# Will this change to a Trainium2 kernel pass its check?

The kernel runs 3 model parts in a row (unet, mamba780, pythia1b) on the 8 cores of one Trainium2 chip. It is written with Tile and Bass and kept as a source tree under src/, which a build step joins into one file. The check builds it, runs it in the instruction-level simulator with the race detector on, and compares the outputs with a reference. The source before the change passes.

## The change

~~~diff
--- a/src/common/arena.py
+++ b/src/common/arena.py
@@ -1,7 +1,7 @@
 from contextlib import contextmanager
 from src.common.kernel import BF, F32, P
 BASE, END = 16512, 229344
-SIZES = dict(CONST=8192, UW=33280, UG=23040, UA=19968, MO=9216, PK=49152, MA=27648, MW=28928, YT=7680, SPARE=5600)
+SIZES = dict(CONST=8192, UW=33280, UG=23040, UA=19968, MO=9216, PK=49152, MA=27648, MW=29568, YT=7680, SPARE=4960)
 START, _at = {}, BASE
 for _name, _size in SIZES.items():
     START[_name] = _at
--- /dev/null
+++ b/src/common/warm.py
@@ -0,0 +1,4 @@
+def warm(k, n, bank):
+    for _ in range(n):
+        k.pe.matmul(bank[:], k.sb["eye_bf"][:], k.sb["warm"][:])
+
--- a/src/mamba/config.py
+++ b/src/mamba/config.py
@@ -6,7 +6,7 @@
 CHUNKS = 10
 EXTRA = 4
 FOLD = ((0, 10, 128), (1, 11, 96), (8, 12, 16), (9, 13, 16))
-Z, U, BC, DT, WIDTH = 0, 384, 768, 1024, 1030
+Z, U, BC, DT, DT_END, WIDTH = 0, 384, 768, 1024, 1030, 1056
 EPS = 1e-5
 MASK = -(2.0**100)
 EIGHT = ("core_a", "core_b", "hbm")
--- a/src/mamba/prep.py
+++ b/src/mamba/prep.py
@@ -2,7 +2,7 @@
 from src.common.consts import repeat_table, second_table
 from src.common.kernel import ALU, BF
 from src.common.stream import RING, TURN, ring
-from src.mamba.config import FOLD, MASK
+from src.mamba.config import DT_END, FOLD, MASK
 from src.mamba.plan import L_BC, L_BCX, L_DT, L_DTX, L_U, L_UX, L_Z, L_ZX, vectors
 NVEC = 13
 def columns_begin(k):
@@ -56,11 +56,12 @@
     for i in (L_Z, L_ZX, L_U, L_UX, L_BC, L_BCX, L_DT, L_DTX):
         v.wait_ge(ring(k, i), TURN * (i // RING + 1))
     for ch in range(10):
-        v.tensor_scalar(s["win"][:, ch], s["win"][:, ch], s["gcol"][:, ch : ch + 1], None, ALU.mult).then_inc(k.sem("mp.w"), 1)
+        w = s["win"][:, ch, 0:DT_END]
+        v.tensor_scalar(w, w, s["gcol"][:, ch : ch + 1], None, ALU.mult).then_inc(k.sem("mp.w"), 1)
 def repeats(k):
     s, v = k.sb, k.dve
     v.wait_ge(k.sem("mp.w"), 10)
     for ch, x, rows in FOLD:
-        w = s["win"][0:rows, ch]
-        v.scalar_tensor_tensor(w, s["win"][0:rows, x], s["gcol"][0:rows, x : x + 1], w, ALU.mult, ALU.add).then_inc(k.sem("mp.w"), 1)
+        w = s["win"][0:rows, ch, 0:DT_END]
+        v.scalar_tensor_tensor(w, s["win"][0:rows, x, 0:DT_END], s["gcol"][0:rows, x : x + 1], w, ALU.mult, ALU.add).then_inc(k.sem("mp.w"), 1)
 
--- a/src/mamba/proj.py
+++ b/src/mamba/proj.py
@@ -1,5 +1,5 @@
 from src.common.exchange import arrival
-from src.mamba.config import CHUNKS, DT, MINE, WIDTH, Z
+from src.mamba.config import CHUNKS, DT, DT_END, MINE, Z
 from src.mamba.norm import GATHER
 def begin(k):
     for piece, value in (("A", 48), ("F", 96), ("B", 48)):
@@ -10,7 +10,7 @@
     s, pe = k.sb, k.pe
     for i in range(3):
         for ch in range(CHUNKS):
-            mm = pe.matmul(bank[:, 6 * i : 6 * i + 6], s["yT"][:, ch, 128 * i : 128 * i + 128], s["win"][:, ch, DT:WIDTH], start=(ch == 0), stop=(ch == 9))
+            mm = pe.matmul(bank[:, 6 * i : 6 * i + 6], s["yT"][:, ch, 128 * i : 128 * i + 128], s["win"][:, ch, DT:DT_END], start=(ch == 0), stop=(ch == 9))
     mm.then_inc(k.sem("mj.pe"), 1)
 def channels(k, bank, first):
     for ch in range(CHUNKS):
--- a/src/pythia/plan.py
+++ b/src/pythia/plan.py
@@ -8,7 +8,7 @@
 PLAN += pack("MA", 0, [("kp", (P, TOK, HEAD), BF)])
 PLAN += pack("UW", 0, [("wup", (P, CHUNKS, 128 * UP), BF)])
 PLAN += [("wdown", (P, UP, 2048), BF, "MW", 0), ("pwo", (P, 2, 2048), BF, "MW", 32768)]
-PLAN += pack("SPARE", 4352, [("prow", (NROWS, 128), BF), ("pcol", (P, NROWS), F32), ("rot", (64, 64), BF)])
+PLAN += pack("SPARE", 3712, [("prow", (NROWS, 128), BF), ("pcol", (P, NROWS), F32), ("rot", (64, 64), BF)])
 PLAN += pack("UA", 2560, [("xrow", (TOK, 128 * OWN), BF)])
 PLAN += pack("UA", 6400, [
     ("xh", (TOK, 128 * OWN), BF), ("xT", (P, CHUNKS, TOK), BF), ("ha", (P, CHUNKS, TOK), BF), ("hm", (P, CHUNKS, TOK), BF), ("pgain", (P, 4, CHUNKS, TOK), BF),
--- a/src/schedule.py
+++ b/src/schedule.py
@@ -1,6 +1,7 @@
 from src.common import arena, stream
 from src.common.exchange import PIECES, arrival, on_rank0_wait, sends_done
 from src.common.kernel import BF
+from src.common.warm import warm
 from src.common.tables import EXP, GELU, SILU, load_table
 from src.mamba import conv as m_conv, decay, gate, norm, output as m_output, plan as mamba, prep, proj, ssd
 from src.pythia import attention as p_attention, ffn, norm as p_norm, output as p_output, plan as pythia, prep as p_prep, qkv as p_qkv
@@ -17,24 +18,25 @@
     load.vectors(k)
     k.act.wait_ge(arrival(k, 0, "B"), 16)
     prep.dmas(k)
+    warm(k, 12, k.ps[7])
     conv.convolve1(k)
     after_gather(k, 0)
-    stream.issue(k, unet.L_C2, weights[unet.L_C2 : unet.EARLY])
-    stream.issue(k, pythia.L_KP, pythia.early(k))
+    stream.issue(k, unet.L_C2, weights[unet.L_C2 : unet.L_KS])
     conv.block2(k)
     prep.columns(k, k.ps[7])
     prep.diagonals(k)
     after_gather(k, 1)
-    stream.issue(k, unet.L_KS, weights[unet.EARLY :])
-    inputs = mamba.loads(k)
-    stream.issue(k, mamba.L_Z, inputs[0:2])
+    stream.issue(k, unet.L_KS, weights[unet.L_KS :])
+    stream.issue(k, pythia.L_KP, pythia.early(k))
+    warm(k, 12, k.ps[0])
     conv.convolve2(k)
     conv.block3(k)
     p_prep.dmas(k)
     after_gather(k, 2)
-    stream.issue(k, mamba.L_U, inputs[2:])
+    stream.issue(k, mamba.L_Z, mamba.loads(k))
     stream.issue(k, mamba.L_O, mamba.output_loads(k))
     stream.issue(k, pythia.L_K, pythia.resident(k, "k"))
+    warm(k, 14, k.ps[7])
     attention.run(k)
     conv.send(k, 3, "gB", 256)
     prep.gains(k)
@@ -42,66 +44,61 @@
     k.pe.wait_ge(k.sem("un.h"), 8)
     p_prep.columns(k, k.ps[5])
     p_prep.keys(k, (k.ps[0], k.ps[1]))
-    after_gather(k, 3)
-    stream.issue(k, pythia.L_Q, pythia.resident(k, "q"))
     output.project(k)
+    warm(k, 16, k.ps[7])
 def mamba_layer(k, y0):
     b = k.ps
     after_gather(k, 4)
-    stream.issue(k, pythia.L_V, pythia.resident(k, "vp"))
+    stream.issue(k, pythia.L_Q, pythia.resident(k, "qvp"))
     stream.issue(k, pythia.L_UP0, pythia.up(k, 0))
     stream.issue(k, pythia.L_UP1, pythia.up(k, 1))
     k.pe.wait_ge(k.sem("pk.ac"), 6)
     output.turn_rows(k)
     norm.squares(k)
     proj.begin(k)
-    got = output.send_rows(k, y0)
     proj.dt(k, b[0])
+    norm.sums(k, b[7])
     proj.channels(k, b[3], 384)
-    norm.sums(k, b[7])
-    for x in range(2):
-        proj.channels(k, b[1 + x], 768 + 128 * x)
+    proj.channels(k, b[1], 768)
+    decay.steps(k, b[0])
+    decay.cumulate(k, b[0])
+    decay.fades(k, 0, b[7])
+    proj.channels(k, b[2], 896)
+    decay.fades(k, 1, b[0])
     norm.spread(k, b[6])
-    decay.steps(k, b[0])
     m_conv.pad(k)
-    m_conv.scale(k, 2)
-    decay.cumulate(k, b[0])
-    for x in range(2):
+    for x in (2, 0, 1):
         m_conv.scale(k, x)
-    for m in (1, 2):
-        proj.channels(k, b[3 + m], 384 + 128 * m)
-    decay.fades(k, 0, b[7])
+    proj.channels(k, b[4], 512)
+    decay.fades(k, 2, b[7])
+    proj.channels(k, b[5], 640)
+    decay.fades(k, 3, b[0])
+    for x in (3, 4):
+        m_conv.scale(k, x)
+    m_conv.taps(k, 0)
+    decay.fades(k, 4, b[7])
+    m_conv.taps(k, 1)
     proj.gate(k, b[6], 2, "mn.dv", 2)
     gate.copy_z(k, 2, b[6])
-    for x in (3, 4):
-        m_conv.scale(k, x)
-    decay.fades(k, 1, b[0])
-    m_conv.taps(k, 0)
-    m_conv.taps(k, 1)
-    proj.gate(k, b[6], 1, "mg.z", 1)
-    decay.fades(k, 2, b[7])
-    gate.copy_z(k, 1, b[6])
-    m_conv.taps(k, 2)
-    decay.fades(k, 3, b[0])
-    proj.gate(k, b[6], 0, "mg.z", 2)
-    gate.copy_z(k, 0, b[6])
-    decay.fades(k, 4, b[7])
-    m_conv.taps(k, 3)
-    m_conv.taps(k, 4)
+    got = output.send_rows(k, y0)
+    for x in (2, 3, 4):
+        m_conv.taps(k, x)
     load_table(k, SILU)
     for x in range(5):
         m_conv.activate(k, x)
+    ssd.link(k, b[7])
+    proj.gate(k, b[6], 1, "mg.z", 1)
+    gate.copy_z(k, 1, b[6])
+    ssd.turn(k)
+    ssd.values(k)
     k.pe.wait_ge(k.sem("mf.ac"), 16)
     m_output.residual24(k, b[0])
-    k.pe.wait_ge(k.sem("mg.z"), 3)
-    m_output.residual(k, b[6])
+    proj.gate(k, b[6], 0, "mg.z", 2)
+    gate.copy_z(k, 0, b[6])
+    m_output.residual(k, b[3])
     k.sp.wait_ge(k.sem("mo.xp"), 1)
     k.sp.wait_ge(k.sem("mj.pe"), 9)
-    weights = pythia.last(k)
-    stream.issue(k, pythia.L_PO, weights[0:2])
-    ssd.link(k, b[7])
-    ssd.turn(k)
-    ssd.values(k)
+    stream.issue(k, pythia.L_PO, pythia.last(k)[0:2])
     gate.silu(k, 2)
     ssd.states(k, b[7], b[0])
     for c in (1, 0):
--- a/src/unet/load.py
+++ b/src/unet/load.py
@@ -34,6 +34,7 @@
     v.memset(s["ones_bf"][:], 1.0)
     v.memset(s["inv64"][:], 1.0 / 64)
     v.memset(s["neghalf"][:], -0.5)
+    v.memset(s["warm"][:], 0.0)
     v.memset(s["vec"][:, ZERO, :], 0.0)
     for g in ("gA", "gB"):
         v.memset(s[g][:, :, COL - 1 : COL], 0.0)
--- a/src/unet/plan.py
+++ b/src/unet/plan.py
@@ -48,12 +48,13 @@
     ("rec0", (P, 512), F32, "UA", 14944),
     ("rec1", (P, 128), F32, "UA", 16992),
     ("inv64", (P, 128), BF, "CONST", 3072),
+    ("warm", (P, 512), BF, "MA", 26400),
     ("neghalf", (P, 128), F32, "CONST", 3456),
     ("pt", (P, 2, 4, 512), BF, "UG", 0),
     ("ptc", (P, 4, 512), BF, "MA", 12288),
     ("yT", (P, CHUNKS, 384), BF, "YT", 0),
 ]
-L_C1, L_C2, L_Q, L_QS, L_K, EARLY, L_KS, L_V, L_VS, L_O = 0, 3, 6, 7, 8, 9, 10, 11, 12, 13
+L_C1, L_C2, L_Q, L_QS, L_K, L_KS, L_V, L_VS, L_O, EARLY = 0, 3, 6, 7, 8, 9, 10, 11, 12, 13
 LOADS = 14
 def _rows(dst, src):
     by = src.rearrange("(r q) n -> r q n", q=160)
~~~

## Review

The change moves arena sizes, weight-load order, projection order and adds warm-up matmuls. This read asks how src/schedule.py orders the layers before the change, so that each moved line can be placed.

~~~text
$ cat -n src/schedule.py | sed -n '1,80p'
1	from src.common import arena, stream
2	from src.common.exchange import PIECES, arrival, on_rank0_wait, sends_done
3	from src.common.kernel import BF
4	from src.common.tables import EXP, GELU, SILU, load_table
5	from src.mamba import conv as m_conv, decay, gate, norm, output as m_output, plan as mamba, prep, proj, ssd
6	from src.pythia import attention as p_attention, ffn, norm as p_norm, output as p_output, plan as pythia, prep as p_prep, qkv as p_qkv
7	from src.unet import attention, conv, load, output, plan as unet
8	def after_gather(k, n):
9	    k.sp.wait_ge(arrival(k, n, "B"), 16 * (n // 2 + 1))
10	def unet_layer(k):
11	    load.dmas(k)
12	    weights = unet.loads(k)
13	    stream.issue(k, 0, weights[0 : unet.L_C2])
14	    load.turn(k)
15	    prep.columns_begin(k)
16	    conv.block1(k)
17	    load.vectors(k)
18	    k.act.wait_ge(arrival(k, 0, "B"), 16)
19	    prep.dmas(k)
20	    conv.convolve1(k)
21	    after_gather(k, 0)
22	    stream.issue(k, unet.L_C2, weights[unet.L_C2 : unet.EARLY])
23	    stream.issue(k, pythia.L_KP, pythia.early(k))
24	    conv.block2(k)
25	    prep.columns(k, k.ps[7])
26	    prep.diagonals(k)
27	    after_gather(k, 1)
28	    stream.issue(k, unet.L_KS, weights[unet.EARLY :])
29	    inputs = mamba.loads(k)
30	    stream.issue(k, mamba.L_Z, inputs[0:2])
31	    conv.convolve2(k)
32	    conv.block3(k)
33	    p_prep.dmas(k)
34	    after_gather(k, 2)
35	    stream.issue(k, mamba.L_U, inputs[2:])
36	    stream.issue(k, mamba.L_O, mamba.output_loads(k))
37	    stream.issue(k, pythia.L_K, pythia.resident(k, "k"))
38	    attention.run(k)
39	    conv.send(k, 3, "gB", 256)
40	    prep.gains(k)
41	    prep.repeats(k)
42	    k.pe.wait_ge(k.sem("un.h"), 8)
43	    p_prep.columns(k, k.ps[5])
44	    p_prep.keys(k, (k.ps[0], k.ps[1]))
45	    after_gather(k, 3)
46	    stream.issue(k, pythia.L_Q, pythia.resident(k, "q"))
47	    output.project(k)
48	def mamba_layer(k, y0):
49	    b = k.ps
50	    after_gather(k, 4)
51	    stream.issue(k, pythia.L_V, pythia.resident(k, "vp"))
52	    stream.issue(k, pythia.L_UP0, pythia.up(k, 0))
53	    stream.issue(k, pythia.L_UP1, pythia.up(k, 1))
54	    k.pe.wait_ge(k.sem("pk.ac"), 6)
55	    output.turn_rows(k)
56	    norm.squares(k)
57	    proj.begin(k)
58	    got = output.send_rows(k, y0)
59	    proj.dt(k, b[0])
60	    proj.channels(k, b[3], 384)
61	    norm.sums(k, b[7])
62	    for x in range(2):
63	        proj.channels(k, b[1 + x], 768 + 128 * x)
64	    norm.spread(k, b[6])
65	    decay.steps(k, b[0])
66	    m_conv.pad(k)
67	    m_conv.scale(k, 2)
68	    decay.cumulate(k, b[0])
69	    for x in range(2):
70	        m_conv.scale(k, x)
71	    for m in (1, 2):
72	        proj.channels(k, b[3 + m], 384 + 128 * m)
73	    decay.fades(k, 0, b[7])
74	    proj.gate(k, b[6], 2, "mn.dv", 2)
75	    gate.copy_z(k, 2, b[6])
76	    for x in (3, 4):
77	        m_conv.scale(k, x)
78	    decay.fades(k, 1, b[0])
79	    m_conv.taps(k, 0)
80	    m_conv.taps(k, 1)
~~~

Lines 1 to 80 showed that the unet layer issues loads in slices bounded by L_C2 and EARLY, and that after_gather holds the SP engine. This read asks which mamba tiles lie in MA, the region that the new warm tile uses, and in MW and SPARE.

~~~text
$ cat -n src/mamba/plan.py | sed -n '1,80p'
1	from concourse import bass
2	from src.common.arena import pack
3	from src.common.kernel import BF, F32, P
4	from src.mamba.config import BC, CHUNKS, DT, EXTRA, MINE, OUT, OUT_A, OUT_B, U, WIDTH, Z
5	from src.unet.plan import LOADS as UNET_LOADS
6	KC = CHUNKS + EXTRA
7	PLAN = pack("CONST", 4096, [("tri", (P, 128), F32), ("ones_f", (P, 128), F32), ("mask4", (P, 512), BF), ("mask_f", (P, 512), F32)])
8	PLAN += pack("MW", 0, [("win", (P, KC, WIDTH), BF)])
9	PLAN += pack("CONST", 1632, [("tri_bf", (P, 128), BF), ("dah", (P, 18), BF), ("dal", (P, 18), BF), ("gT24", (P, 3, 24), BF)])
10	PLAN += pack("MO", 0, [("wom", (P, 24, OUT), BF)])
11	PLAN += pack("UG", 0, [("G", (P, 24, 384), BF)])
12	PLAN += pack("UA", 6400, [
13	    ("E", (P, 18, 128), BF), ("vald", (P, 3, MINE), BF), ("vald2", (P, 2, MINE), BF), ("S1", (P, MINE), BF), ("S2", (P, MINE), BF),
14	    ("ysum", (P, 2, MINE), F32)])
15	PLAN += pack("UA", 19456, [("wcol", (P, 10), BF), ("sel", (P, 4, OUT_B), BF)])
16	PLAN += pack("UG", 18432, [
17	    ("link", (P, 384), BF), ("put2", (P, 2, 128), BF), ("y1a", (P, 3, OUT_A), BF), ("y1b", (P, 3, OUT_B), BF), ("xb", (P, 3, OUT_B), BF),
18	    ("G24", (P, 24, 24), BF), ("ssg24", (24, 8), F32), ("y24", (24, OUT), BF), ("x24", (24, OUT), BF)])
19	PLAN += pack("MA", 0, [("sq", (P, CHUNKS, 384), BF)])
20	PLAN += pack("MA", 0, [("sz", (P, 3, MINE), BF), ("mg", (P, 3, MINE), BF), ("gT", (P, 3, 384), BF), ("sqj", (P, MINE), BF)])
21	PLAN += pack("MA", 7680, [("Rb", (P, 384), F32), ("uS", (P, 5, 392), BF), ("valT", (P, 3, 384), BF), ("putT", (P, 384), BF), ("getT", (P, 384), BF)])
22	PLAN += pack("MA", 16992, [
23	    ("dg", (P, 20, 128), BF), ("dskip", (P, 3, 128), BF), ("mvrow", (17, 128), BF), ("trow", (4, 640), BF), ("brow3", (1, 18), BF),
24	    ("gcol", (P, 17), F32), ("tapc", (P, 20), F32), ("b18", (P, 18), F32), ("skc", (P, 3), F32), ("rst", (P, 3), F32),
25	    ("dx", (P, 18), F32), ("dl", (P, 18), F32), ("dt", (P, 18), F32), ("da", (P, 18), F32), ("na", (P, 6), F32), ("nrl", (P, 18), F32),
26	    ("tot", (P, 18), F32), ("er", (P, 18), F32), ("de", (P, 18), F32), ("et", (P, 18), F32), ("ssq", (P, 3), F32),
27	    ("ssg", (P, 8, 3), F32), ("rs", (P, 3), F32), ("rs24", (24, 1), F32), ("selx", (P, 4, OUT_B), F32)])
28	FIRST = UNET_LOADS
29	L_Z, L_ZX, L_U, L_UX, L_BC, L_BCX, L_DT, L_DTX, L_O = range(FIRST, FIRST + 9)
30	LOADS = FIRST + 9
31	def _rows(dst, src):
32	    by = src.rearrange("(r q) n -> r q n", q=160)
33	    return [(dst[:, 0:8], src.rearrange("(r q) n -> q r n", q=160)[0:128])] + [(dst[:, 8 + h], by[:, 128 + h : 160 : 2]) for h in range(2)]
34	def _extra(dst, src):
35	    last = src[1408:1440].rearrange("(c h) n -> c h n", h=2)
36	    return [(dst[:, 10], src[1280:1408]), (dst[0:96, 11], src[1440:1536]), (dst[0:16, 12:14], last)]
37	def loads(k):
38	    win, w = k.sb["win"], {x: k.ins[f"mamba780_w_{x}"] for x in ("z", "u", "dt")}
39	    mine = w["u"][:, bass.ds(k.rank(k.sp) * MINE, MINE)]
40	    out = []
41	    for at, n, src in ((Z, MINE, w["z"]), (U, MINE, mine), (BC, 256, w["u"][:, 3072:3328]), (DT, 6, w["dt"])):
42	        out += [_rows(win[:, :, at : at + n], src[0:1280]), _extra(win[:, :, at : at + n], src)]
43	    return out
44	def output_loads(k):
45	    w, rank = k.sb["wom"], k.rank(k.sp)
46	    by = k.ins["mamba780_w_o"].rearrange("(k p) n -> p k n", p=128)
47	    a, b = by[:, :, bass.ds(rank * OUT_A, OUT_A)], by[:, :, bass.ds(rank * OUT_B + 1280, OUT_B)]
48	    return [[(w[:, 0:12, 0:OUT_A], a[:, 0:12]), (w[:, 12:24, 0:OUT_A], a[:, 12:24]), (w[:, :, OUT_A:OUT], b)]]
49	def vectors(k):
50	    s, ins = k.sb, {x: k.ins[f"mamba780_{x}"] for x in ("g_a", "taps", "dt_bias", "a_log", "skip", "g_o")}
51	    g, r = ins["g_a"], s["mvrow"]
52	    by = g[0:1280].rearrange("(r q) -> r q", q=160)
53	    out = [(r[0:8, :], by[:, 0:128], False)]
54	    out += [(r[8 + h : 9 + h, :].rearrange("o (r c) -> o r c", r=8), by[:, 128 + h : 160 : 2].unsqueeze(0), True) for h in range(2)]
55	    out += [(r[10:11, :], g[1280:1408].unsqueeze(0), False), (r[11:12, 0:96], g[1440:1536].unsqueeze(0), False)]
56	    out += [(r[12 + h : 13 + h, 0:16], g[1408 + h : 1440 : 2].unsqueeze(0), True) for h in range(2)]
57	    out += [(r[14:17, :], ins["g_o"].rearrange("(m p) -> m p", p=128), False)]
58	    mine = ins["taps"][:, bass.ds(k.rank(k.act) * MINE, MINE)]
59	    out += [(s["trow"][:, 0:384], mine, False), (s["trow"][:, 384:640], ins["taps"][:, 3072:3328], False)]
60	    return out + [(s["brow3"][:, 6 * i : 6 * i + 6], ins[x].unsqueeze(0), False) for i, x in enumerate(("dt_bias", "a_log", "skip"))]
~~~

The diff changes SIZES of MW and SPARE by 640 bytes. This read asks how src/common/arena.py places and checks tiles, and whether YT or another region shifts with MW.

~~~text
$ cat -n src/common/arena.py | sed -n '1,60p'
1	from contextlib import contextmanager
2	from src.common.kernel import BF, F32, P
3	BASE, END = 16512, 229344
4	SIZES = dict(CONST=8192, UW=33280, UG=23040, UA=19968, MO=9216, PK=49152, MA=27648, MW=28928, YT=7680, SPARE=5600)
5	START, _at = {}, BASE
6	for _name, _size in SIZES.items():
7	    START[_name] = _at
8	    _at += _size
9	assert _at <= END, _at
10	def pack(region, byte, tensors):
11	    rows = []
12	    for name, shape, dtype in tensors:
13	        size = 2 if dtype == BF else 4
14	        for n in shape[1:]:
15	            size *= n
16	        rows.append((name, shape, dtype, region, byte))
17	        byte += (size + 31) // 32 * 32
18	    assert byte <= SIZES[region], (region, name, byte)
19	    return rows
20	def place(k, plan):
21	    for name, shape, dtype, region, byte in plan:
22	        k.sb[name] = k.nc.alloc_sbuf_tensor_at(name, list(shape), dtype, offset=START[region] + byte)
23	def banks(k):
24	    for i in range(8):
25	        k.ps[i] = k.nc.alloc_psum_tensor(f"bank{i}", [P, 512], F32)
26	@contextmanager
27	def section(k, name, dram=()):
28	    k.sb.touched, k.ps.touched, done = frozenset(), frozenset(), {}
29	    with k.tc.tile_critical(name=name, done=done):
30	        yield
31	        fins = {k.sem(f"{name}.{e}"): eng for e, eng in (("pe", k.pe), ("act", k.act), ("dve", k.dve), ("pool", k.pool), ("sp", k.sp))}
32	        tiles = [t[:] for t in (*(k.sb[n] for n in sorted(k.sb.touched)), *(k.ps[i] for i in sorted(k.ps.touched)), *dram)]
33	        for fin, eng in fins.items():
34	            eng.nop().then_inc(fin, 1)
35	            done[(fin, 1)] = tiles
~~~

The plans put warm at MA 26400 and a mamba pack from MA 16992 that ends in selx. This read asks what load.dmas and load.turn do with the new memset and which PE waits follow it.

~~~text
$ cat -n src/unet/load.py | sed -n '1,80p'
1	from concourse import bass
2	from src.common.kernel import ALU, BF
3	from src.common.tables import SILU, load_table
4	from src.common.consts import first_table
5	from src.unet.config import COL, POS, S1, TIME, VECTORS, ZERO
6	NV = len(VECTORS)
7	def dmas(k):
8	    s, ins, ld, lv = k.sb, k.ins, k.sem("in.x"), k.sem("in.v")
9	    table = k.nc.inline_tensor(first_table(), name="first_table")
10	    k.act.dma_start(out=s["eye"][:], in_=table[:, 0:128]).then_inc(ld, 16)
11	    k.pool.remote_dma_hostgen_rebase()
12	    k.sp.dma_start(out=s["xt"][:], in_=ins["unet_x"].rearrange("(i p) c -> p i c", p=128)).then_inc(ld, 16)
13	    k.sp.dma_start(out=s["groups_f"][:], in_=table[:, 128:640]).then_inc(k.sem("in.g"), 16)
14	    for i, name in enumerate(VECTORS):
15	        row = ins[f"unet_{name}"]
16	        row = row if name == "time" else row.unsqueeze(0)
17	        k.act.dma_start(out=s["vrow"][i : i + 1, :], in_=row).then_inc(k.sem("in.v1") if i < 2 else lv, 16)
18	    load_table(k, SILU)
19	    odd = k.rank(k.act) % 2
20	    for i, x in enumerate("qk"):
21	        row = ins[f"unet_b_{x}"].unsqueeze(0)
22	        k.act.dma_start(out=s["brow"][2 * i : 2 * i + 1, :], in_=row[:, bass.ds(odd * 192, 128)]).then_inc(lv, 16)
23	        for half in (0, 64):
24	            k.act.dma_start(out=s["brow"][2 * i + 1 : 2 * i + 2, half : half + 64], in_=row[:, 128:192]).then_inc(lv, 16)
25	    row = ins["unet_b_v"].unsqueeze(0)
26	    k.act.dma_start(out=s["brv"][:, 0:128], in_=row[:, bass.ds(odd * 192, 128)]).then_inc(lv, 16)
27	    k.act.dma_start(out=s["brv"][:, 128:160], in_=row[:, bass.ds(odd * 32 + 128, 32)]).then_inc(lv, 16)
28	def four(k, n):
29	    src = k.sb["vrow"][0:n, 128:160].unsqueeze(1).to_broadcast([n, 4, 32])
30	    return k.dve.tensor_copy(k.sb["vrow4"][0:n].rearrange("p (j c) -> p j c", j=4), src)
31	def turn(k):
32	    s, v, pe = k.sb, k.dve, k.pe
33	    ld, dv, tp = k.sem("in.x"), k.sem("in.dv"), k.sem("in.pe")
34	    v.memset(s["ones_bf"][:], 1.0)
35	    v.memset(s["inv64"][:], 1.0 / 64)
36	    v.memset(s["neghalf"][:], -0.5)
37	    v.memset(s["vec"][:, ZERO, :], 0.0)
38	    for g in ("gA", "gB"):
39	        v.memset(s[g][:, :, COL - 1 : COL], 0.0)
40	        v.memset(s[g][:, :, COL + POS : COL + POS + 1], 0.0)
41	    v.wait_ge(ld, 32)
42	    v.tensor_copy(s["eye_bf"][:], s["eye"][:]).then_inc(dv, 1)
43	    v.wait_ge(k.sem("in.v1"), 32)
44	    four(k, 2).then_inc(dv, 1)
45	    wide, fold, cols, eye = k.ps[0][:].bitcast(BF), k.ps[1][:].bitcast(BF), k.ps[2][:].bitcast(BF), s["eye_bf"]
46	    pe.wait_ge(dv, 1)
47	    for i in range(4):
48	        pe.transpose(wide[:, 128 * i : 128 * i + 128], s["xt"][:, i, 0:128], eye[:])
49	    for i in range(4):
50	        mm = pe.transpose(fold[32 * i : 32 * i + 32, 0:128], s["xt"][:, i, 128:160], eye[:], tile_position=(0, 32 * i))
51	    mm.then_inc(tp, 1)
52	    pe.wait_ge(dv, 2)
53	    pe.transpose(cols[:, 0:2], s["vrow"][0:2, 0:128], eye[0:2, 0:2])
54	    pe.transpose(cols[:, 16:18], s["vrow4"][0:2], eye[0:2, 0:2]).then_inc(tp, 1)
55	    v.wait_ge(tp, 2)
56	    for tile in range(2):
57	        v.tensor_copy(s["vec"][:, 0:2, tile], cols[:, 16 * tile : 16 * tile + 2]).then_inc(dv, 1)
58	    v.wait_ge(k.sem("in.g"), 16)
59	    v.tensor_copy(s["groups"][:], s["groups_f"][:]).then_inc(dv, 1)
60	def vectors(k):
61	    s, v, pe, dv, tp = k.sb, k.dve, k.pe, k.sem("in.dv"), k.sem("in.pe")
62	    cols, eye = k.ps[2][:].bitcast(BF), s["eye_bf"]
63	    v.wait_ge(k.sem("in.v"), 16 * (NV - 2 + 8))
64	    four(k, NV).then_inc(dv, 1)
65	    pe.wait_ge(dv, 6)
66	    pe.transpose(cols[:, 0:NV], s["vrow"][0:NV, 0:128], eye[0:NV, 0:NV])
67	    pe.transpose(cols[:, 16 : 16 + NV], s["vrow4"][0:NV], eye[0:NV, 0:NV])
68	    pe.transpose(cols[:, 32:36], s["brow"][:], eye[0:4, 0:4])
69	    pe.matmul(k.ps[3][:, 0:160], s["ones_bf"][0:1, :], s["brv"][:]).then_inc(tp, 1)
70	    v.wait_ge(tp, 3)
71	    for tile in range(2):
72	        v.tensor_copy(s["vec"][:, 2:NV, tile], cols[:, 16 * tile + 2 : 16 * tile + NV]).then_inc(dv, 1)
73	    v.tensor_copy(s["bcol"][:], cols[:, 32:36])
74	    v.tensor_copy(s["bvb"][:], k.ps[3][:, 0:160]).then_inc(dv, 1)
75	    v.wait_ge(dv, 9)
76	    v.tensor_scalar(s["bcol"][:, 0:2], s["bcol"][:, 0:2], 0.125, None, ALU.mult)
77	    v.tensor_tensor(s["vec"][:, S1], s["vec"][:, S1], s["vec"][:, TIME], ALU.add).then_inc(dv, 1)
~~~

The schedule showed prep.columns_begin, columns, diagonals, gains and repeats in the unet layer around the new warm lines. This read asks which engines and waits those parts use, and whether they write bytes near MA 26400.

~~~text
$ cat -n src/mamba/prep.py | sed -n '1,70p'
1	from concourse import bass
2	from src.common.consts import repeat_table, second_table
3	from src.common.kernel import ALU, BF
4	from src.common.stream import RING, TURN, ring
5	from src.mamba.config import FOLD, MASK
6	from src.mamba.plan import L_BC, L_BCX, L_DT, L_DTX, L_U, L_UX, L_Z, L_ZX, vectors
7	NVEC = 13
8	def columns_begin(k):
9	    k.dve.memset(k.sb["prow"][:], 0.0)
10	    k.dve.memset(k.sb["mvrow"][:], 0.0).then_inc(k.sem("mp.dv"), 1)
11	def dmas(k):
12	    ld = k.sem("mp.ld")
13	    table = k.nc.inline_tensor(second_table(MASK), name="second_table")
14	    pick = k.nc.inline_tensor(repeat_table().reshape(8 * 128, 128), name="repeat_table")
15	    k.act.wait_ge(k.sem("mp.dv"), 1)
16	    for dst, src, slow in vectors(k):
17	        k.act.dma_start(out=dst, in_=src, allow_slow_non_contiguous=slow).then_inc(ld, 16)
18	    k.act.dma_start(out=k.sb["tri"][:], in_=table[:, 0:128]).then_inc(ld, 16)
19	    k.act.dma_start(out=k.sb["ones_f"][:], in_=table[:, 128:256]).then_inc(ld, 16)
20	    k.act.dma_start(out=k.sb["mask_f"][:], in_=table[:, 256:768]).then_inc(ld, 16)
21	    mine = pick[bass.ds(k.rank(k.act) * 128, 128), :]
22	    k.act.dma_start(out=k.sb["selx"][:].rearrange("p i n -> p (i n)"), in_=mine).then_inc(ld, 16)
23	def columns(k, bank):
24	    s, pe, v, tp, dv = k.sb, k.pe, k.dve, k.sem("mp.pe"), k.sem("mp.dv")
25	    eye, b = s["eye_bf"], bank[:].bitcast(BF)
26	    pe.wait_ge(k.sem("mp.ld"), 16 * (NVEC + 4))
27	    pe.transpose(b[:, 0:17], s["mvrow"][:], eye[0:17, 0:17])
28	    for m in range(5):
29	        pe.transpose(b[:, 32 + 4 * m : 36 + 4 * m], s["trow"][:, 128 * m : 128 * m + 128], eye[0:4, 0:4])
30	    pe.matmul(bank[:, 64:82], s["ones_bf"][0:1, :], s["brow3"][:]).then_inc(tp, 1)
31	    v.memset(s["wcol"][:], 1.0)
32	    v.wait_ge(tp, 1)
33	    v.tensor_copy(s["mask4"][:], s["mask_f"][:]).then_inc(dv, 1)
34	    v.tensor_copy(s["gcol"][:], b[:, 0:17]).then_inc(dv, 1)
35	    v.tensor_copy(s["tapc"][:], b[:, 32:52]).then_inc(dv, 1)
36	    v.tensor_copy(s["b18"][:], bank[:, 64:82]).then_inc(dv, 1)
37	    v.wait_ge(dv, 5)
38	    v.tensor_copy(s["skc"][0:64, :], s["b18"][0:64, 12:18:2])
39	    v.tensor_copy(s["skc"][64:128, :], s["b18"][64:128, 13:18:2]).then_inc(dv, 1)
40	    v.wait_ge(dv, 6)
41	    v.memset(s["wcol"][:, 0:1], 2.0)
42	    v.memset(s["wcol"][0:96, 1:2], 2.0)
43	    v.memset(s["wcol"][0:16, 8:10], 2.0)
44	    v.tensor_copy(s["tri_bf"][:], s["tri"][:])
45	    v.tensor_copy(s["sel"][:], s["selx"][:]).then_inc(dv, 1)
46	def diagonals(k):
47	    s, v = k.sb, k.dve
48	    v.wait_ge(k.sem("mp.dv"), 7)
49	    for i in range(20):
50	        v.tensor_scalar(s["dg"][:, i], s["eye_bf"][:], s["tapc"][:, i : i + 1], None, ALU.mult)
51	    for m in range(3):
52	        mm = v.tensor_scalar(s["dskip"][:, m], s["eye_bf"][:], s["skc"][:, m : m + 1], None, ALU.mult)
53	    mm.then_inc(k.sem("mp.dv"), 1)
54	def gains(k):
55	    s, v = k.sb, k.dve
56	    for i in (L_Z, L_ZX, L_U, L_UX, L_BC, L_BCX, L_DT, L_DTX):
57	        v.wait_ge(ring(k, i), TURN * (i // RING + 1))
58	    for ch in range(10):
59	        v.tensor_scalar(s["win"][:, ch], s["win"][:, ch], s["gcol"][:, ch : ch + 1], None, ALU.mult).then_inc(k.sem("mp.w"), 1)
60	def repeats(k):
61	    s, v = k.sb, k.dve
62	    v.wait_ge(k.sem("mp.w"), 10)
63	    for ch, x, rows in FOLD:
64	        w = s["win"][0:rows, ch]
65	        v.scalar_tensor_tensor(w, s["win"][0:rows, x], s["gcol"][0:rows, x : x + 1], w, ALU.mult, ALU.add).then_inc(k.sem("mp.w"), 1)
~~~

The schedule places warm after prep.dmas, before convolve2, before attention and after output.project. This read asks which banks and waits src/unet/conv.py uses around the first two of these.

~~~text
$ cat -n src/unet/conv.py | sed -n '1,80p'
1	from src.common.exchange import PIECES, arrival, gather160
2	from src.common.groupnorm import DVE_STEPS, combine, moments
3	from src.common.kernel import ACT, ALU, BF
4	from src.common.stream import RING, TURN, ring
5	from src.unet.config import B1, B2, BA, CHUNKS, COL, CUT, G1, G2, GA, S1, S2, ZERO
6	from src.unet.plan import L_C1, L_C2
7	def convolve(k, c, w, first, g, wide, fold):
8	    pe, cv = k.pe, k.sem("un.cv")
9	    def taps(chunks, a, b, begin, end):
10	        for j in range(3):
11	            i = first + j
12	            pe.wait_ge(ring(k, i), TURN * (i // RING + 1))
13	            for ch in chunks:
14	                at = COL - 1 + j
15	                mm = pe.matmul(wide[:, a:b], w[:, ch, j, 0:128], g[:, ch, at + a : at + b], start=(begin and j + ch == 0),
16	                               stop=(end and j == 2 and ch == 7), skip_group_check=True)
17	        return mm
18	    pe.wait_ge(arrival(k, c, "A"), 16)
19	    taps(range(8), 0, 256, True, False)
20	    pe.wait_ge(arrival(k, c, "F"), 32)
21	    taps((8, 9), 0, 512, False, False)
22	    pe.wait_ge(arrival(k, c, "B"), 16)
23	    taps(range(8), 256, 512, False, True).then_inc(cv, 1)
24	    for j in range(3):
25	        for ch in range(CHUNKS):
26	            for q in range(4):
27	                at = COL - 1 + j + 128 * q
28	                mm = pe.matmul(fold[32 * q : 32 * q + 32, 0:128], w[:, ch, j, 128:160], g[:, ch, at : at + 128],
29	                               start=(j + ch == 0), stop=(j * CHUNKS + ch == 29), tile_position=(0, 32 * q))
30	    mm.then_inc(cv, 1)
31	def activate(k, n, src0, src1, func):
32	    s, a, h = k.sb, k.act, k.sem("un.h")
33	    if n:
34	        a.wait_ge(k.sem("agl"), PIECES * n)
35	    a.wait_ge(k.sem("gn.dv"), DVE_STEPS * n + 18)
36	    a.activation(s["h0"][:], src0, func, bias=s["gn_bi"][:, 0:1], scale=s["gn_sc"][:, 0:1]).then_inc(h, 1)
37	    a.wait_ge(k.sem("gn.dv"), DVE_STEPS * n + 19)
38	    a.activation(s["h1"][:], src1, func, bias=s["gn_bi"][:, 1:2], scale=s["gn_sc"][:, 1:2]).then_inc(h, 1)
39	def send(k, n, buf, cut):
40	    k.pool.wait_ge(k.sem("un.h"), 2 * n + 2)
41	    gather160(k, n, k.sb[buf], COL, k.sb["h0"][:], k.sb["h1"], cut)
42	def block1(k):
43	    s, vec, v, a = k.sb, k.sb["vec"], k.dve, k.act
44	    wide, fold = k.ps[0][:].bitcast(BF)[:, 0:512], k.ps[1][:].bitcast(BF)[:, 0:128]
45	    v.wait_ge(k.sem("in.dv"), 5)
46	    moments(k, 0, 0, wide, vec[:, ZERO])
47	    moments(k, 0, 1, fold, vec[:, ZERO])
48	    combine(k, 0, vec[:, G1], vec[:, B1], vec[:, ZERO])
49	    a.wait_ge(k.sem("gn.dv"), 7)
50	    a.copy(s["x0"][:], wide)
51	    a.copy(s["x1"][:], fold)
52	    activate(k, 0, wide, fold, ACT.Silu)
53	    send(k, 0, "gA", CUT)
54	def convolve1(k):
55	    convolve(k, 0, k.sb["wc1"], L_C1, k.sb["gA"], k.ps[4], k.ps[5])
56	def block2(k):
57	    vec, v, cv = k.sb["vec"], k.dve, k.sem("un.cv")
58	    wide, fold = k.ps[4][:], k.ps[5][:, 0:128]
59	    v.wait_ge(k.sem("in.dv"), 10)
60	    for a, src in enumerate((wide, fold)):
61	        v.wait_ge(cv, 1 + a)
62	        moments(k, 1, a, src, vec[:, S1])
63	    combine(k, 1, vec[:, G2], vec[:, B2], vec[:, S1])
64	    activate(k, 1, wide, fold, ACT.Silu)
65	    send(k, 1, "gB", CUT)
66	def convolve2(k):
67	    convolve(k, 1, k.sb["wc2"], L_C2, k.sb["gB"], k.ps[2], k.ps[3])
68	def block3(k):
69	    s, vec, v, cv, dv = k.sb, k.sb["vec"], k.dve, k.sem("un.cv"), k.sem("un.res")
70	    v.wait_ge(k.sem("un.h"), 2)
71	    for a, (out, bank, x) in enumerate((("xn0", k.ps[2][:], "x0"), ("xn1", k.ps[3][:, 0:128], "x1"))):
72	        v.wait_ge(cv, 3 + a)
73	        v.scalar_tensor_tensor(s[out][:], bank, vec[:, S2, a : a + 1], s[x][:], ALU.add, ALU.add).then_inc(dv, 1)
74	        v.wait_ge(dv, 1 + a)
75	        moments(k, 2, a, s[out][:], vec[:, ZERO])
76	    combine(k, 2, vec[:, GA], vec[:, BA], vec[:, ZERO])
77	    activate(k, 2, s["xn0"][:], s["xn1"][:], ACT.Identity)
78	    send(k, 2, "gA", 256)
~~~

Packing from MA 16992 puts selx at 25920 to 26432, so warm at 26400 shares 32 bytes; prep.py line 22 loads selx on ACT's queue. Line 46 of src/unet/load.py has PE wait for DVE's cast, which follows the place of the new memset on DVE. This asks which lines signal or wait on mp.ld, mp.dv and mp.pe, to see whether anything orders the selx load after PE.

~~~text
$ grep -rnE 'mp\.(ld|dv|pe)|un\.h"|ps\[7\]|ps\[0\]' src
src/mamba/decay.py:6:    a.wait_ge(k.sem("mp.dv"), 5)
src/mamba/prep.py:10:    k.dve.memset(k.sb["mvrow"][:], 0.0).then_inc(k.sem("mp.dv"), 1)
src/mamba/prep.py:12:    ld = k.sem("mp.ld")
src/mamba/prep.py:15:    k.act.wait_ge(k.sem("mp.dv"), 1)
src/mamba/prep.py:24:    s, pe, v, tp, dv = k.sb, k.pe, k.dve, k.sem("mp.pe"), k.sem("mp.dv")
src/mamba/prep.py:26:    pe.wait_ge(k.sem("mp.ld"), 16 * (NVEC + 4))
src/mamba/prep.py:48:    v.wait_ge(k.sem("mp.dv"), 7)
src/mamba/prep.py:53:    mm.then_inc(k.sem("mp.dv"), 1)
src/schedule.py:25:    prep.columns(k, k.ps[7])
src/schedule.py:42:    k.pe.wait_ge(k.sem("un.h"), 8)
src/schedule.py:44:    p_prep.keys(k, (k.ps[0], k.ps[1]))
src/unet/output.py:33:    bank, eye = k.ps[0][:].bitcast(BF), s["eye_bf"]
src/unet/conv.py:32:    s, a, h = k.sb, k.act, k.sem("un.h")
src/unet/conv.py:40:    k.pool.wait_ge(k.sem("un.h"), 2 * n + 2)
src/unet/conv.py:44:    wide, fold = k.ps[0][:].bitcast(BF)[:, 0:512], k.ps[1][:].bitcast(BF)[:, 0:128]
src/unet/conv.py:70:    v.wait_ge(k.sem("un.h"), 2)
src/unet/attention.py:97:    rec, mixed, sums, h = (("rec0", k.ps[0][:], k.ps[1][:], "h0"), ("rec1", k.ps[6][:, 0:128], k.ps[7][:, 0:128], "h1"))[i]
src/unet/attention.py:106:    v.tensor_tensor(s[h][:], mixed, s[rec][:], ALU.mult).then_inc(k.sem("un.h"), 1)
src/unet/attention.py:124:    minus_max(k, k.ps[0], ((0, 0, range(4)), (64, 1, range(4))), 8)
src/unet/attention.py:126:    k.act.copy(k.sb["mrow"][:], k.ps[0][:]).then_inc(k.sem("un.ex"), 1)
src/unet/load.py:45:    wide, fold, cols, eye = k.ps[0][:].bitcast(BF), k.ps[1][:].bitcast(BF), k.ps[2][:].bitcast(BF), s["eye_bf"]
src/unet/qkv.py:10:    pe, w, g, bank = k.pe, k.sb["wq"], k.sb["gA"], k.ps[0]
src/unet/qkv.py:55:    a.activation(s["q0"][:], k.ps[0][:], ACT.Identity, bias=s["bcol"][:, 0:1], scale=0.125).then_inc(qa, 1)
~~~

PE's wait on mp.ld stands in prep.columns, after the first warm, and the grep showed no PE wait on mp.dv. src/unet/conv.py takes arrival from src/common/exchange.py. This read asks what increments it and whether a gather's arrival could order ACT's load of selx, or DVE's copies out of bank 7, against PE.

~~~text
$ cat -n src/common/exchange.py | sed -n '1,60p'
1	from concourse.replica_groups import get_cc_xor_peer_info
2	from src.common.kernel import CORES
3	PIECES = 64
4	def arrival(k, n, piece):
5	    return k.sem(f"ag{n % 2}{piece}")
6	def gather160(k, n, buf, col, wide, fold, cut):
7	    width = wide.shape[1]
8	    js = width // 128
9	    send = k.pool.remote_dma_broadcast_einops
10	    def straight(piece, a, b):
11	        send(buf[:, 0:8, col + a : col + b], wide[:, a:b], repeat="R p t -> S p R t", remote_sem=arrival(k, n, piece), local_sem=k.sem("agl"))
12	    straight("A", 0, cut)
13	    for h in range(2):
14	        src = fold[h : 32 * js : 2, :]
15	        send(buf[:, 8 + h, col : col + width], src, repeat="R (j c) t -> S (R c) (j t)", sizes={"j": js},
16	             remote_sem=arrival(k, n, "F"), local_sem=k.sem("agl"))
17	    straight("B", cut, width)
18	def to_rank0(k, moves, sem):
19	    gain = {}
20	    for arm in k.pool.switch_core_id(n=128):
21	        r = arm.logical % CORES
22	        if r == 0:
23	            k.pool.nop()
24	            continue
25	        peer = get_cc_xor_peer_info(arm.logical, r)
26	        todo = moves(r)
27	        for dst, src in todo:
28	            k.pool.remote_dma(dst, src, k.sem(sem), k.sem("p2p"), peer.peer_pid, peer.peer_routing_id, peer.peer_dma_mask)
29	        gain.setdefault(r, set()).add(len(todo) * peer.peer_dma_mask.bit_count())
30	    assert all(len(g) == 1 for g in gain.values()), gain
31	    return sum(g.pop() for g in gain.values())
32	def on_rank0_wait(k, sem, value):
33	    for arm in k.pool.switch_core_id(n=128):
34	        if arm.logical % CORES == 0:
35	            k.pool.wait_ge(k.sem(sem), value)
36	        else:
37	            k.pool.nop()
38	def sends_done(k, transfers):
39	    for arm in k.pool.switch_core_id(n=128):
40	        r = arm.logical % CORES
41	        if r:
42	            k.pool.wait_ge(k.sem("p2p"), transfers * get_cc_xor_peer_info(arm.logical, r).peer_dma_mask.bit_count())
43	        else:
44	            k.pool.nop()
~~~

Arrivals count gathers from peers and mention neither selx nor bank 7. The mamba layer's projections move in the change too, so their waits must be known. This read asks what mj.pe counts src/mamba/proj.py signals.

~~~text
$ cat -n src/mamba/proj.py | sed -n '1,50p'
1	from src.common.exchange import arrival
2	from src.mamba.config import CHUNKS, DT, MINE, WIDTH, Z
3	from src.mamba.norm import GATHER
4	def begin(k):
5	    for piece, value in (("A", 48), ("F", 96), ("B", 48)):
6	        k.pe.wait_ge(arrival(k, GATHER, piece), value)
7	    k.pe.wait_ge(k.sem("mp.w"), 14)
8	    k.pe.wait_ge(k.sem("un.y"), 4)
9	def dt(k, bank):
10	    s, pe = k.sb, k.pe
11	    for i in range(3):
12	        for ch in range(CHUNKS):
13	            mm = pe.matmul(bank[:, 6 * i : 6 * i + 6], s["yT"][:, ch, 128 * i : 128 * i + 128], s["win"][:, ch, DT:WIDTH], start=(ch == 0), stop=(ch == 9))
14	    mm.then_inc(k.sem("mj.pe"), 1)
15	def channels(k, bank, first):
16	    for ch in range(CHUNKS):
17	        mm = k.pe.matmul(bank[:, 0:384], k.sb["win"][:, ch, first : first + 128], k.sb["yT"][:, ch], start=(ch == 0), stop=(ch == 9))
18	    mm.then_inc(k.sem("mj.pe"), 1)
19	def gate(k, bank, i, sem, value):
20	    k.pe.wait_ge(k.sem(sem), value)
21	    for ch in range(CHUNKS):
22	        mm = k.pe.matmul(bank[:, 0:384], k.sb["yT"][:, ch, 128 * i : 128 * i + 128], k.sb["win"][:, ch, Z : Z + MINE], start=(ch == 0), stop=(ch == 9))
23	    mm.then_inc(k.sem("mj.pe"), 1)
~~~

The moved order of fades, scales, taps and projections turns on counts kept in several files. This asks which lines of src/mamba/decay.py wait on or signal their semaphores, to compare counts with the new order.

~~~text
$ grep -rnE 'wait_ge|then_inc' src/mamba/decay.py
6:    a.wait_ge(k.sem("mp.dv"), 5)
7:    a.activation(s["na"][:], s["b18"][:, 6:12], ACT.Exp).then_inc(ac, 1)
8:    v.wait_ge(k.sem("mj.pe"), 1)
9:    v.wait_ge(k.sem("mn.pool"), 1)
10:    v.tensor_tensor(blocks(s["dx"][:]), blocks(bank[:, 0:18]), s["rst"][:].unsqueeze(2).to_broadcast([128, 3, 6]), ALU.mult).then_inc(dv, 1)
11:    v.wait_ge(dv, 1)
12:    v.tensor_tensor(blocks(s["dx"][:]), blocks(s["dx"][:]), s["b18"][:, 0:6].unsqueeze(1).to_broadcast([128, 3, 6]), ALU.add).then_inc(dv, 1)
13:    a.wait_ge(dv, 2)
14:    a.activation(s["dl"][:], s["dx"][:], ACT.Abs).then_inc(ac, 1)
15:    a.wait_ge(ac, 2)
16:    a.activation(s["dl"][:], s["dl"][:], ACT.Exp, scale=-1.0).then_inc(ac, 1)
17:    a.wait_ge(ac, 3)
18:    a.activation(s["dl"][:], s["dl"][:], ACT.Ln, bias=1.0).then_inc(ac, 1)
19:    v.wait_ge(ac, 4)
20:    v.scalar_tensor_tensor(s["dt"][:], s["dx"][:], 0.0, s["dl"][:], ALU.max, ALU.add).then_inc(dv, 1)
21:    v.wait_ge(dv, 3)
23:    v.scalar_tensor_tensor(blocks(s["da"][:]), blocks(s["dt"][:]), -1.0, na, ALU.mult, ALU.mult).then_inc(dv, 1)
24:    v.wait_ge(dv, 4)
25:    v.tensor_copy(s["dah"][:], s["da"][:]).then_inc(dv, 1)
26:    v.wait_ge(dv, 5)
27:    v.tensor_tensor(s["dal"][:], s["da"][:], s["dah"][:], ALU.subtract).then_inc(dv, 1)
30:    pe.wait_ge(dv, 4)
32:    pe.matmul(bank[:, 18:36], s["ones_f"][:], s["da"][:]).then_inc(k.sem("md.pe"), 1)
33:    v.wait_ge(k.sem("md.pe"), 1)
34:    v.tensor_scalar(s["nrl"][:], bank[:, 0:18], -1.0, None, ALU.mult).then_inc(dv, 1)
35:    v.tensor_copy(s["tot"][:], bank[:, 18:36]).then_inc(dv, 1)
36:    v.wait_ge(dv, 8)
37:    v.tensor_tensor(s["de"][:], s["tot"][:], s["nrl"][:], ALU.add).then_inc(dv, 1)
38:    a.wait_ge(dv, 9)
39:    a.activation(s["er"][:], s["nrl"][:], ACT.Exp, scale=-1.0).then_inc(ac, 1)
40:    a.activation(s["de"][:], s["de"][:], ACT.Exp).then_inc(ac, 1)
41:    a.activation(s["et"][:], s["tot"][:], ACT.Exp).then_inc(ac, 1)
46:        pe.wait_ge(k.sem("md.dv"), 9)
48:        pe.wait_ge(fa, 4 * (g - 1))
55:    mm.then_inc(fp, 1)
56:    a.wait_ge(fp, g + 1)
59:        a.activation(s["E"][:, q], bank[:, 128 * i : 128 * i + 128], ACT.Exp, bias=s["nrl"][:, q : q + 1]).then_inc(fa, 1)
~~~

The mamba convolution's taps write banks and its scale drains them while the new order puts taps earlier than some projections. This read asks for the counts m_conv.scale, taps and activate wait on.

~~~text
$ cat -n src/mamba/conv.py | sed -n '1,60p'
1	from src.common.kernel import ACT, ALU
2	TAPS = (3, 4, 0, 1, 2)
3	LEFT = 8
4	PLACE = (1, 2, 0, 3, 4)
5	def pad(k):
6	    k.dve.memset(k.sb["uS"][:, :, 0:LEFT], 0.0).then_inc(k.sem("mc.dv"), 1)
7	def scale(k, x):
8	    v = k.dve
9	    v.wait_ge(k.sem("mn.dv"), 2)
10	    v.wait_ge(k.sem("mj.pe"), 2 + PLACE[x])
11	    v.tensor_tensor(k.sb["uS"][:, x, LEFT : LEFT + 384], k.ps[1 + x][:, 0:384], k.sb["Rb"][:], ALU.mult).then_inc(k.sem("mc.dv"), 1)
12	def taps(k, x):
13	    pe, s = k.pe, k.sb
14	    pe.wait_ge(k.sem("mc.dv"), 2 + PLACE[x])
15	    for j in range(4):
16	        at = LEFT - 3 + j
17	        mm = pe.matmul(k.ps[1 + x][:, 0:384], s["dg"][:, 4 * TAPS[x] + j], s["uS"][:, x, at : at + 384], start=(j == 0), stop=(j == 3))
18	    mm.then_inc(k.sem("mc.pe"), 1)
19	def activate(k, x):
20	    a, s = k.act, k.sb
21	    out = s["putT"][:] if x == 0 else s["getT"][:] if x == 1 else s["valT"][:, x - 2]
22	    a.wait_ge(k.sem("mc.pe"), 1 + x)
23	    a.activation(out, k.ps[1 + x][:, 0:384], ACT.Silu).then_inc(k.sem("mc.ac"), 1)
~~~

The decay grep shows decay.steps waits on mn.pool 1, and it now precedes norm.spread. This asks whether mn.pool and rst come from norm.sums or from norm.spread, which decides a deadlock.

~~~text
$ cat -n src/mamba/norm.py | sed -n '1,60p'
1	from src.common.exchange import arrival
2	from src.common.kernel import ACT, ALU
3	from src.mamba.config import CH, CHUNKS, EPS
4	GATHER = 4
5	SPLIT = (("mn.sqd", range(0, 6)), ("mn.sqa", range(6, 10)))
6	def squares(k):
7	    y, sq = k.sb["yT"], k.sb["sq"]
8	    for eng in (k.dve, k.act):
9	        for piece, value in (("A", 48), ("F", 96), ("B", 48)):
10	            eng.wait_ge(arrival(k, GATHER, piece), value)
11	    for ch in SPLIT[0][1]:
12	        k.dve.tensor_tensor(sq[:, ch], y[:, ch], y[:, ch], ALU.mult).then_inc(k.sem("mn.sqd"), 1)
13	    for ch in SPLIT[1][1]:
14	        k.act.activation(sq[:, ch], y[:, ch], ACT.Square).then_inc(k.sem("mn.sqa"), 1)
15	def sums(k, bank):
16	    s, pe, v, tp, dv = k.sb, k.pe, k.dve, k.sem("mn.pe"), k.sem("mn.dv")
17	    for name, chunks in SPLIT:
18	        pe.wait_ge(k.sem(name), len(chunks))
19	    for i in range(3):
20	        for ch in range(CHUNKS):
21	            mm = pe.matmul(bank[:, i : i + 1], s["sq"][:, ch, 128 * i : 128 * i + 128], s["wcol"][:, ch : ch + 1], start=(ch == 0), stop=(ch == 9))
22	    mm.then_inc(tp, 1)
23	    v.wait_ge(tp, 1)
24	    v.tensor_scalar(s["rst"][:], bank[:, 0:3], 1.0 / CH, EPS, ALU.mult, ALU.add).then_inc(dv, 1)
25	    k.pool.wait_ge(dv, 1)
26	    k.pool.tensor_tensor(s["rst"][:], s["rst"][:], s["neghalf"][:, 0:3], ALU.pow).then_inc(k.sem("mn.pool"), 1)
27	def spread(k, bank):
28	    s, pe, tp = k.sb, k.pe, k.sem("mn.pe")
29	    pe.wait_ge(k.sem("mn.pool"), 1)
30	    for i in range(3):
31	        mm = pe.matmul(bank[:, 128 * i : 128 * i + 128], s["rst"][:, i : i + 1].to_broadcast([128, 128]), s["eye"][:])
32	    mm.then_inc(tp, 1)
33	    k.dve.wait_ge(tp, 2)
34	    k.dve.tensor_copy(s["Rb"][:], bank[:, 0:384]).then_inc(k.sem("mn.dv"), 1)
~~~

Open hazards include selx against warm and bank 7 at the third warm.

## Verdict

1. MW grows by 640 bytes and SPARE shrinks by 640, so the total stays. win needs 14*1056*2 = 29568 bytes, which fits; pwo ends at MW 40960 = 29568+7680+3712, where prow starts. DT_END keeps the padding out of dt, gains and repeats.
2. Mamba: mn.pool comes from norm.sums, ahead of decay.steps; mj.pe counts 2 to 6 match PLACE. No cycle was found in these. send_rows was not opened and stays open.
3. warm is 1024 bytes at MA 26400 to 27424. From 16992 the mamba pack puts selx at 25920 to 26432, so 32 bytes are shared.
4. DVE's memset precedes the mp.dv increment, so it is ordered before the load of selx. The first warm on PE reads those bytes, while ACT's queue loads selx after arrival 0 B and mp.dv 1. The matmuls increment nothing, and PE waits for mp.ld later, in prep.columns. Nothing orders read and write: this weighs most and should fire.
5. The third warm writes bank 7, which DVE copies read in prep.columns; convolve2 waits on arrivals and rings, not on mp.dv. This is a second likely race.

Forecast: data race.

## The check

~~~text
tile_stack_unet_mamba780_pythia1b.py: 35 modules, 1701 lines
E   concourse.bass_interp.WorkerRaceCondition: Worker process crashed during simulation: 1 (exit code 1), 2 (exit code 1), 3 (exit code 1), 4 (exit code 1), 5 (exit code 1), 6 (exit code 1), 7 (exit code 1), 8 (exit code 1)
E   Worker 1 raised bass_rust.RaceCondition: Single-core race (core 0)
E   WRITE(timed_kernel/selx_207) without proper synchronization with prior op READ(timed_kernel/warm_140) which is PE instruction #34, but this WRITE is only synchronized with PE instructions through #18. The current op is SDMA packets on HWDGE queue of Activation (qActDynamicHW) engines 0,1,2,3,4,5,6,7,8,9,10,11,12,13,14,15 (#35 on engine 0).
E   Prior Instruction I-422 :  PE Matmult out=[dt.float32@bank7_set:[[512, 128], [1, 512]]] in=[dt.bfloat16@timed_kernel/warm_140_set:[[512, 128], [1, 512]], dt.bfloat16@timed_kernel/eye_bf_97_set:[[128, 128], [1, 128]]] start_tensor_calc=True stop_tensor_calc=True tile_size=(128, 128) tile_position=(0, 0)  layer=timed_kernel
E   Current Instruction I-410 : ACT DMACopy out=[dt.float32@timed_kernel/selx_207_set:[[128, 128], [1, 128]], R64[Activation_bcreg0_lo:Activation_bcreg0_hi]] in=[dt.float32@repeat_table_set:R[Activation_tmp_4724][[128, 128], [1, 128]], R64[Activation_bcreg0_lo:Activation_bcreg0_hi]] queue=qActDynamicHW mode=Copy oob_is_err=True cce_op=AluOpType.bypass single_packet=False ant_dge_precooked=True  update:S[mp_ld]+=16 layer=timed_kernel
E   Prior READ AP: PhysicalAccessPattern(ap=[[512, 128], [1, 512]], offset=0, dtype=dt.bfloat16, dynamic_ap_info=None, memref='timed_kernel/warm_140', memsetref='timed_kernel/warm_140_set', shape_register=None, bass_ap=None)
E   Current WRITE AP: PhysicalAccessPattern(ap=[[128, 128], [1, 128]], offset=0, dtype=dt.float32, dynamic_ap_info=None, memref='timed_kernel/selx_207', memsetref='timed_kernel/selx_207_set', shape_register=None, bass_ap=None)
E   Shadow view of prior READ:138
E   Shadow view of current WRITE:293
E   Prior Instruction Traceback:
E     File "test_sim_stack_unet_mamba780_pythia1b.py", line 1161, in test_tile_stack_unet_mamba780_pythia1b
E       _rtest()
E     File "test_sim_stack_unet_mamba780_pythia1b.py", line 867, in test_tile_stack_unet_mamba780_pythia1b
E       _ret = tile_stack_unet_mamba780_pythia1b_kernel(tc, ins, outs)
E     File "src/main.py:9, in tile_stack_unet_mamba780_pythia1b_kernel
E       schedule__run(common_kernel__Kernel(tc, ins, outs))
E     File "src/schedule.py:174, in schedule__run
E       schedule__unet_layer(k)
E     File "src/schedule.py:21, in schedule__unet_layer
E       common_warm__warm(k, 12, k.ps[7])
E     File "src/common/warm.py:3, in common_warm__warm
E       k.pe.matmul(bank[:], k.sb["eye_bf"][:], k.sb["warm"][:])
E   Current Instruction Traceback:
E     File "test_sim_stack_unet_mamba780_pythia1b.py", line 1161, in test_tile_stack_unet_mamba780_pythia1b
E       _rtest()
E     File "test_sim_stack_unet_mamba780_pythia1b.py", line 867, in test_tile_stack_unet_mamba780_pythia1b
E       _ret = tile_stack_unet_mamba780_pythia1b_kernel(tc, ins, outs)
E     File "src/main.py:9, in tile_stack_unet_mamba780_pythia1b_kernel
E       schedule__run(common_kernel__Kernel(tc, ins, outs))
E     File "src/schedule.py:174, in schedule__run
E       schedule__unet_layer(k)
E     File "src/schedule.py:20, in schedule__unet_layer
E       mamba_prep__dmas(k)
E     File "src/mamba/prep.py:22, in mamba_prep__dmas
E       k.act.dma_start(out=k.sb["selx"][:].rearrange("p i n -> p (i n)"), in_=mine).then_inc(ld, 16)
E   caused by RuntimeError: in instruction I-410: OpDebugInfo(OpDebugInfoData { op_name: None, tensorizer_id: None, filename: Some("tile_stack_unet_mamba780_pythia1b.py"), lineno: Some(604), bass_funcname: Some("mamba_prep__dmas"), kernel_name: Some("test_tile_stack_unet_mamba780_pythia1b:timed_kernel"), 
E   (The other workers' errors are in this exception's `raised`, and on stderr.)
1 failed
~~~

## Finding the cause

The run confirmed a race of ACT's selx load with PE's warm read. Bank 7 at the third warm stays open: this read asks whether p_prep.dmas, which stands between convolve2 and that warm, makes PE wait for DVE.

~~~text
$ cat -n src/pythia/prep.py | sed -n '1,60p'
1	from src.common.kernel import ACT, ALU, BF
2	from src.common.stream import RING, TURN, ring
3	from src.pythia.config import CHUNKS, COS, NROWS, ROT, ROWS, SCALE, SIN, TOK
4	from src.pythia.plan import L_KP
5	NVEC = len(ROWS) + 4
6	def dmas(k):
7	    s, ld, ins = k.sb, k.sem("pp.ld"), k.ins
8	    at = 0
9	    for name, n in ROWS:
10	        k.act.dma_start(out=s["prow"][at : at + n, :], in_=ins[f"pythia1b_{name}"].rearrange("(k p) -> k p", p=128)).then_inc(ld, 16)
11	        at += n
12	    for row, name in ((COS, "cos"), (SIN, "sin")):
13	        for half in (0, ROT):
14	            k.act.dma_start(out=s["prow"][row : row + 1, half : half + ROT], in_=ins[f"pythia1b_{name}"]).then_inc(ld, 16)
15	def columns(k, bank):
16	    s, pe, v, dv = k.sb, k.pe, k.dve, k.sem("pp.dv")
17	    b, eye, rot = bank[:].bitcast(BF), s["eye"], s["rot"]
18	    pe.wait_ge(k.sem("pp.ld"), 16 * NVEC)
19	    pe.transpose(b[:, 0:NROWS], s["prow"][:], s["eye_bf"][0:NROWS, 0:NROWS]).then_inc(k.sem("pp.pe"), 1)
20	    v.wait_ge(k.sem("pp.pe"), 1)
21	    v.tensor_copy(s["pcol"][:], b[:, 0:NROWS]).then_inc(dv, 1)
22	    cos, sin = s["pcol"][:, COS : COS + 1], s["pcol"][:, SIN : SIN + 1]
23	    v.wait_ge(dv, 1)
24	    v.tensor_scalar(sin[32:64], sin[32:64], -1.0, None, ALU.mult).then_inc(dv, 1)
25	    v.tensor_scalar(rot[:], eye[0:64, 0:64], cos[0:64], None, ALU.mult).then_inc(dv, 1)
26	    v.wait_ge(dv, 3)
27	    v.scalar_tensor_tensor(rot[:, 0:32], eye[0:64, 32:64], sin[0:64], rot[:, 0:32], ALU.mult, ALU.add).then_inc(dv, 1)
28	    v.scalar_tensor_tensor(rot[:, 32:64], eye[0:64, 0:32], sin[0:64], rot[:, 32:64], ALU.mult, ALU.add).then_inc(dv, 1)
29	def keys(k, banks):
30	    s, pe, a, kp, ka = k.sb, k.pe, k.act, k.sem("pk.pe"), k.sem("pk.ac")
31	    pe.wait_ge(ring(k, L_KP), TURN * (L_KP // RING + 1))
32	    for g in range(6):
33	        m, b0, bank = g // 3, 8 * (g % 3), banks[g % 2][:].bitcast(BF)
34	        if g >= 2:
35	            pe.wait_ge(ka, g - 1)
36	        for i in range(8):
37	            mm = pe.transpose(bank[:, 128 * i : 128 * i + 128], s["kp"][:, b0 + i, 128 * m : 128 * m + 128], s["eye_bf"][:])
38	        mm.then_inc(kp, 1)
39	        a.wait_ge(kp, g + 1)
40	        a.activation(s["kT"][:, m, b0 : b0 + 8].rearrange("p b s -> p (b s)"), bank, ACT.Copy, scale=SCALE).then_inc(ka, 1)
41	def gains(k):
42	    for i in range(4):
43	        src = k.sb["pcol"][:, CHUNKS * i : CHUNKS * i + CHUNKS].unsqueeze(2).to_broadcast([128, CHUNKS, TOK])
44	        k.dve.tensor_copy(k.sb["pgain"][:, i], src).then_inc(k.sem("pg.dv"), 1)
~~~

A place for warm that is free of the other tiles in MA and below its end at 27648 would avoid shared bytes. This asks for the complete list of lines in src that name the region MA.

~~~text
$ grep -rnE '\"MA\"|MA=' src
src/mamba/plan.py:19:PLAN += pack("MA", 0, [("sq", (P, CHUNKS, 384), BF)])
src/mamba/plan.py:20:PLAN += pack("MA", 0, [("sz", (P, 3, MINE), BF), ("mg", (P, 3, MINE), BF), ("gT", (P, 3, 384), BF), ("sqj", (P, MINE), BF)])
src/mamba/plan.py:21:PLAN += pack("MA", 7680, [("Rb", (P, 384), F32), ("uS", (P, 5, 392), BF), ("valT", (P, 3, 384), BF), ("putT", (P, 384), BF), ("getT", (P, 384), BF)])
src/mamba/plan.py:22:PLAN += pack("MA", 16992, [
src/pythia/plan.py:8:PLAN += pack("MA", 0, [("kp", (P, TOK, HEAD), BF)])
src/pythia/plan.py:18:PLAN += pack("MA", 7680, [("rv", (P, 8, 2 * TOK), F32), ("y2row", (TOK, 2048), BF), ("po", (P, CHUNKS, TOK), F32), ("ysl", (P, 2, TOK), F32),
src/common/arena.py:4:SIZES = dict(CONST=8192, UW=33280, UG=23040, UA=19968, MO=9216, PK=49152, MA=27648, MW=29568, YT=7680, SPARE=4960)
src/unet/plan.py:51:    ("warm", (P, 512), BF, "MA", 26400),
src/unet/plan.py:54:    ("ptc", (P, 4, 512), BF, "MA", 12288),
~~~

send_rows stayed open, and the change moves it behind later PE work. src/schedule.py line 8 takes the module output from src.unet, while m_output is src/mamba/output.py. This read asks for the lines of src/mamba/output.py from 50 on.

~~~text
$ cat -n src/mamba/output.py | sed -n '50,100p'
50	    p.remote_dma_broadcast_einops(x[:, 8 * OUT_A :], y[:, OUT_A:OUT], **how)
51	def block_scale(k, c):
52	    k.dve.wait_ge(k.sem("mg.r"), 32)
53	    scale(k, k.sb["rs"][:, c : c + 1], k.sb["ssg"][:, :, c], k.sem("mo.dv"), 6 - 2 * c, k.sem("mo.pool"))
54	def project(k, c, bank):
55	    s, pe = k.sb, k.pe
56	    pe.wait_ge(k.sem("mg.r"), 32)
57	    for kk in range(24):
58	        mm = pe.matmul(bank[:, 0:OUT], s["G"][:, kk, 128 * c : 128 * c + 128], s["wom"][:, kk], start=(kk == 0), stop=(kk == 23))
59	    mm.then_inc(k.sem("mo.pe"), 1)
60	def evacuate(k, c, bank):
61	    s, v, n = k.sb, k.dve, 3 - c
62	    rs = s["rs"][:, c : c + 1]
63	    v.wait_ge(k.sem("mo.x"), 1)
64	    v.wait_ge(k.sem("mo.pool"), n)
65	    v.wait_ge(k.sem("mo.pe"), n)
66	    v.scalar_tensor_tensor(s["y1a"][:, c], bank[:, 0:OUT_A], rs, s["xt"][:, c], ALU.mult, ALU.add)
67	    v.scalar_tensor_tensor(s["y1b"][:, c], bank[:, OUT_A:OUT], rs, s["xb"][:, c], ALU.mult, ALU.add).then_inc(k.sem("mo.y"), 1)
68	def rows(k, dram):
69	    a, b = k.sb["y1a"][:], k.sb["y1b"][:]
70	    out = dram.rearrange("(i p) c -> p i c", p=128)
71	    first = 8 * OUT_A
72	    def moves(r):
73	        return [(out[:, :, OUT_A * r : OUT_A * r + OUT_A], a), (out[:, :, first + OUT_B * r : first + OUT_B * r + OUT_B], b)]
74	    k.pool.wait_ge(k.sem("mo.y"), 3)
75	    k.sp.wait_ge(k.sem("mo.y"), 3)
76	    for dst, src in moves(0):
77	        k.sp.dma_start(out=dst, in_=src).then_inc(k.sem("mo.own"), 16)
78	    return to_rank0(k, moves, "mo.rows")
~~~

The moved send_rows is imported in schedule.py as part of the module output, which is the unet one. This asks which waits and increments src/unet/output.py has, including turn_rows and un.y.

~~~text
$ grep -rnE 'def |wait_ge|then_inc|to_rank0|bank' src/unet/output.py
1:from src.common.exchange import arrival, gather160, to_rank0
6:def project(k):
8:    def part(chunks, a, b, first, last):
12:    pe.wait_ge(ring(k, L_O), TURN * (L_O // RING + 1))
13:    pe.wait_ge(arrival(k, 3, "A"), 32)
15:    pe.wait_ge(arrival(k, 3, "F"), 64)
17:    pe.wait_ge(arrival(k, 3, "B"), 32)
18:    part(range(8), 256, 512, False, True).then_inc(o, 1)
24:    mm.then_inc(o, 1)
25:    v.wait_ge(o, 1)
26:    v.scalar_tensor_tensor(s["x0"][:], k.ps[2][:], vec[:, BO, 0:1], s["xn0"][:], ALU.add, ALU.add).then_inc(y, 1)
27:    v.wait_ge(o, 2)
28:    v.scalar_tensor_tensor(s["x1"][:], k.ps[3][:, 0:128], vec[:, BO, 1:2], s["xn1"][:], ALU.add, ALU.add).then_inc(y, 1)
29:    k.pool.wait_ge(y, 2)
31:def turn_rows(k):
33:    bank, eye = k.ps[0][:].bitcast(BF), s["eye_bf"]
34:    pe.wait_ge(y, 2)
36:        pe.transpose(bank[:, 128 * i : 128 * i + 128], s["x0"][:, 128 * i : 128 * i + 128], eye[:])
37:    pe.transpose(bank[:, 512:640], s["x1"][:], eye[:]).then_inc(o, 1)
38:    v.wait_ge(o, 3)
39:    v.tensor_copy(s["xt"][:, :, 0:128], bank[:, 0:512].rearrange("p (i c) -> p i c", i=4)).then_inc(y, 1)
40:    v.tensor_copy(s["xt"][:, :, 128:160], bank[:, 512:640].rearrange("p (j c) -> p j c", j=4)).then_inc(y, 1)
41:def send_rows(k, dram):
44:    k.sp.wait_ge(y, 4)
45:    k.sp.dma_start(out=own[:, :, 0:MINE], in_=xt).then_inc(k.sem("un.own"), 16)
46:    k.pool.wait_ge(y, 4)
47:    return to_rank0(k, lambda r: [(own[:, :, MINE * r : MINE * r + MINE], xt)], "un.rows")
~~~

PE's waits in attention stand after the third warm, so they cannot order its write after DVE's copies from bank 7. This asks which lines of src/unet/attention.py wait or signal, and from which engine.

~~~text
$ grep -rnE 'def |wait_ge|then_inc|ps\[' src/unet/attention.py
7:def score(k, t):
9:    lo, hi = (k.ps[b] for b in RING[t % 2])
12:        pe.wait_ge(k.sem("un.qa"), 1)
13:        pe.wait_ge(k.sem("un.qd"), 1)
15:        pe.wait_ge(k.sem("un.qa"), 2)
16:        pe.wait_ge(k.sem("un.qd"), 2)
18:        pe.wait_ge(k.sem("un.mx"), 2 * t - 2)
20:        pe.wait_ge(k.sem("un.ex"), 1)
22:    pe.matmul(hi[:], q[64:128, at : at + 128], key[64:128, :]).then_inc(k.sem("un.sc"), 1)
23:def maximum(k, t):
25:    v.wait_ge(k.sem("un.sc"), t + 1)
28:        v.tensor_reduce(k.sb["negm"][:, head, col : col + 1], k.ps[bank][:], AXIS.X, ALU.max, negate=True).then_inc(k.sem("un.mx"), 1)
29:def spread(k, bank, base, head, cols):
34:def minus_max(k, bank, rows, value):
35:    k.pe.wait_ge(k.sem("un.mx"), value)
38:    mm.then_inc(k.sem("un.st"), 1)
39:def scores_t(k, bank, cols, base, key, q, mrow):
43:def own(k, rt):
46:        pe.wait_ge(ex, 1)
47:        pe.wait_ge(k.sem("un.qa"), 2)
48:        pe.wait_ge(k.sem("un.qd"), 2)
50:        pe.wait_ge(k.sem("un.qd"), 3)
52:        pe.wait_ge(ex, 2 * rt - 1)
55:        mm = scores_t(k, k.ps[b], slice(0, 512), 64 * i, s["k0"][:, r], s["q0"][:], s["mrow"][:])
56:    mm.then_inc(k.sem("un.st"), 1)
58:        a.wait_ge(k.sem("un.st"), 5)
59:        a.copy(s["mrowc"][:], k.ps[6][:, 0:256]).then_inc(ex, 1)
60:    a.wait_ge(k.sem("un.st"), 2 + rt if rt < 3 else 6)
62:        a.activation(s["pt"][:, i, rt], k.ps[b][:], ACT.Exp).then_inc(ex, 1)
63:def shared(k, pair):
65:    pe.wait_ge(ex, 8 if pair == 0 else 10)
69:            bank, cols = k.ps[TURNED[pair][half]], slice(256 * rt, 256 * rt + 256)
71:    mm.then_inc(k.sem("un.st"), 1)
72:    a.wait_ge(k.sem("un.st"), 7 + pair)
74:        src = k.ps[TURNED[pair][half]][:].rearrange("p (r t) -> p r t", r=2)
75:        a.activation(s["ptc"][:, 2 * pair : 2 * pair + 2, 256 * half : 256 * half + 256], src, ACT.Exp).then_inc(ex, 1)
76:def mix_own(k, rt):
77:    k.pe.wait_ge(k.sem("un.ex"), 2 * rt + 3 if rt < 3 else 10)
79:        k.pe.wait_ge(k.sem("un.mx"), 12)
83:            mm = k.pe.matmul(k.ps[bank][64 * head : 64 * head + 64, :], val, k.sb["pt"][:, head, rt], start=(rt == 0), stop=(rt == 3),
(59 lines in all)
~~~

In attention.py PE waits on un.qd in score and in own; the lines printed show no wait on mp.dv. Whether bank 7 is ordered at the third warm stays open. This asks which bank and waits src/common/groupnorm.py uses around the warm lines.

~~~text
$ grep -rnE 'ps\[|wait_ge|then_inc|def ' src/common/groupnorm.py
4:def moments(k, n, a, src, shift):
9:    v.bn_stats(st, src).then_inc(dv, 1)
10:    v.wait_ge(dv, at + 1)
11:    v.bn_aggr(mv[:, two], st).then_inc(dv, 1)
12:    v.wait_ge(dv, at + 2)
13:    v.tensor_tensor(mean, mean, shift[:, a : a + 1], ALU.add).then_inc(dv, 1)
14:    v.wait_ge(dv, at + 3)
15:    v.scalar_tensor_tensor(var, mean, mean, var, ALU.mult, ALU.add).then_inc(dv, 1)
16:    v.wait_ge(dv, at + 4)
17:    v.tensor_copy(hi[:, two], mv[:, two]).then_inc(dv, 1)
18:    v.wait_ge(dv, at + 5)
19:    v.tensor_tensor(lo[:, two], mv[:, two], hi[:, two], ALU.subtract).then_inc(dv, 1)
20:    k.pe.wait_ge(dv, at + 6)
21:    bank = k.ps[6]
28:        mm.then_inc(k.sem("gn.pe"), 1)
29:def combine(k, n, gain, bias, shift):
33:    v.wait_ge(k.sem("gn.pe"), n + 1)
34:    v.tensor_scalar(gm[:], k.ps[6][:, 0:4], 1.0 / SIZE, None, ALU.mult).then_inc(dv, 1)
35:    v.wait_ge(dv, at + 1)
36:    v.tensor_tensor(sc[:], mean, mean, ALU.mult).then_inc(dv, 1)
37:    v.wait_ge(dv, at + 2)
38:    v.scalar_tensor_tensor(sc[:], e2, EPS, sc[:], ALU.add, ALU.subtract).then_inc(dv, 1)
39:    k.pool.wait_ge(dv, at + 3)
40:    k.pool.tensor_tensor(sc[:], sc[:], k.sb["neghalf"][:, 0:2], ALU.pow).then_inc(k.sem("gn.pool"), 1)
41:    v.tensor_tensor(ms[:], shift, mean, ALU.subtract).then_inc(dv, 1)
42:    v.wait_ge(k.sem("gn.pool"), n + 1)
43:    v.tensor_tensor(sc[:], sc[:], gain, ALU.mult).then_inc(dv, 1)
44:    v.wait_ge(dv, at + 5)
46:        v.scalar_tensor_tensor(bi[:, a : a + 1], ms[:, a : a + 1], sc[:, a : a + 1], bias[:, a : a + 1], ALU.mult, ALU.add).then_inc(dv, 1)
~~~

The groupnorm grep showed moments holding PE for gn.dv, and block3 runs it on DVE after prep.columns, so bank 7 at the third warm is ordered and the suspicion is withdrawn. Does the kernel pass once warm starts where selx ends?

The message names ACT's DMA write of selx, src/mamba/prep.py line 22, not ordered after PE's matmul read of warm, src/common/warm.py line 3, reached from src/schedule.py line 21. The two tiles share SBUF bytes. The mamba pack starts at MA 16992 and ends in selx, 4*32*4 = 512 bytes at 25920 to 26432. The change's line 51 of src/unet/plan.py puts warm, 512*2 = 1024 bytes, at MA 26400, so 26400 to 26432 belong to both. The placement uses alloc_sbuf_tensor_at with fixed offsets. ACT waits for arrival 0 B and mp.dv 1, and the warm matmuls signal nothing. Moving warm to 26432 ends it at 27456, inside MA's 27648.

~~~diff
--- a/src/unet/plan.py
+++ b/src/unet/plan.py
@@ -48,7 +48,7 @@
     ("rec0", (P, 512), F32, "UA", 14944),
     ("rec1", (P, 128), F32, "UA", 16992),
     ("inv64", (P, 128), BF, "CONST", 3072),
-    ("warm", (P, 512), BF, "MA", 26400),
+    ("warm", (P, 512), BF, "MA", 26432),
     ("neghalf", (P, 128), F32, "CONST", 3456),
     ("pt", (P, 2, 4, 512), BF, "UG", 0),
     ("ptc", (P, 4, 512), BF, "MA", 12288),
~~~

The kernel likely passes. The selx race should vanish, since the tiles no longer share bytes. Bank 7 at the third warm is likely ordered, because PE waits for gn.dv in block3, which DVE reaches after the copies in prep.columns.

~~~text
tile_stack_unet_mamba780_pythia1b.py: 35 modules, 1701 lines
E   concourse.bass_interp.WorkerRaceCondition: Worker process crashed during simulation: 1 (exit code 1), 2 (exit code 1), 3 (exit code 1), 4 (exit code 1), 5 (exit code 1), 6 (exit code 1), 7 (exit code 1), 8 (exit code 1)
E   Worker 1 raised bass_rust.PsumBankConflict: PSUM bank conflict (core 0): DVE READ(bank0) and the earlier PE WRITE(bank0) both use PSUM bank 0, partitions 0-31, and nothing orders them: the earlier instruction is PE instruction #1011 and engine DVE is only synchronized with PE instructions through #987. Two engines may not access one 2048-byte PSUM bank within the same 32-partition quadrant at the same time, reads included and whether or not their bytes overlap (here partitions 0-127 on PE and 0-23 on DVE): the bank is one single-ported RAM per partition and the hardware does not arbitrate. On trn2 the NEFF runs to completion and NRT reports TRAINIUM_NC_ERROR_TYPE_PSUM_COLLISION (NRT_EXEC_COMPLETED_WITH_ERR, code 1004), a colliding read can return corrupted data and a colliding Activation or DVE write is mostly dropped; measured for every pairing of a PE write, an Activation read or write and a DVE read or write in one block, clean across quadrants and across banks. Order the two with a semaphore wait, or put them on different banks. (neuron-cc's scheduler fences such pairs, in a 
E   Prior Instruction I-2310 :  PE Matmult out=[dt.float32@bank0_set:[[512, 128], [1, 384]]] in=[dt.bfloat16@timed_kernel/vald2_158_set+384:[[768, 128], [1, 384]], dt.bfloat16@timed_kernel/put2_165_set+128:[[256, 128], [1, 128]]] start_tensor_calc=True stop_tensor_calc=True tile_size=(128, 128) tile_position=(0, 0)  update:S[ms_pe]++1 layer=timed_kernel
E   Current Instruction I-2265 : DVE TensorCopy wait:S[mo_pe24]>=1 out=[dt.bfloat16@timed_kernel/x24_172_set:[[192, 24], [1, 160]]] in=[dt.bfloat16@bank0_set:[[1024, 24], [1, 160]]]  layer=timed_kernel
E   Prior WRITE AP: PhysicalAccessPattern(ap=[[512, 128], [1, 384]], offset=0, dtype=dt.float32, dynamic_ap_info=None, memref='bank0', memsetref='bank0_set', shape_register=None, bass_ap=None)
E   Current READ AP: PhysicalAccessPattern(ap=[[1024, 24], [1, 160]], offset=0, dtype=dt.bfloat16, dynamic_ap_info=None, memref='bank0', memsetref='bank0_set', shape_register=None, bass_ap=None)
E   Prior Instruction Traceback:
E     File "test_sim_stack_unet_mamba780_pythia1b.py", line 1161, in test_tile_stack_unet_mamba780_pythia1b
E       _rtest()
E     File "test_sim_stack_unet_mamba780_pythia1b.py", line 867, in test_tile_stack_unet_mamba780_pythia1b
E       _ret = tile_stack_unet_mamba780_pythia1b_kernel(tc, ins, outs)
E     File "src/main.py:9, in tile_stack_unet_mamba780_pythia1b_kernel
E       schedule__run(common_kernel__Kernel(tc, ins, outs))
E     File "src/schedule.py:176, in schedule__run
E       schedule__mamba_layer(k, y0)
E     File "src/schedule.py:103, in schedule__mamba_layer
E       mamba_ssd__states(k, b[7], b[0])
E     File "src/mamba/ssd.py:53, in mamba_ssd__states
E       pe.matmul(bank[:, 0:mamba_config__MINE], s["put2"][:, c], s["vald2"][:, c]).then_inc(sp, 1)
E   Current Instruction Traceback:
E     File "test_sim_stack_unet_mamba780_pythia1b.py", line 1161, in test_tile_stack_unet_mamba780_pythia1b
E       _rtest()
E     File "test_sim_stack_unet_mamba780_pythia1b.py", line 867, in test_tile_stack_unet_mamba780_pythia1b
E       _ret = tile_stack_unet_mamba780_pythia1b_kernel(tc, ins, outs)
E     File "src/main.py:9, in tile_stack_unet_mamba780_pythia1b_kernel
E       schedule__run(common_kernel__Kernel(tc, ins, outs))
E     File "src/schedule.py:176, in schedule__run
E       schedule__mamba_layer(k, y0)
E     File "src/schedule.py:95, in schedule__mamba_layer
E       mamba_output__residual24(k, b[0])
E     File "src/mamba/output.py:24, in mamba_output__residual24
E       v.tensor_copy(s["x24"][:, 0:mamba_config__OUT_A], b[0:24, 0:mamba_config__OUT_A])
E   (The other workers' errors are in this exception's `raised`, and on stderr.)
1 failed
~~~

The selx report is gone; DVE's residual24 read of bank 0 is unordered against states, whose PE waits include ms.dv 7, signalled earlier on DVE. This asks whether residual's bank 3 read is ordered before inside 0 by PE waits in ssd.py.

~~~text
$ cat -n src/mamba/ssd.py | sed -n '48,115p'
48	def states(k, bank1, bank2):
49	    s, pe, v, sp, dv = k.sb, k.pe, k.dve, k.sem("ms.pe"), k.sem("ms.dv")
50	    pe.wait_ge(dv, 7)
51	    pe.wait_ge(k.sem("ms.ac"), 2)
52	    for c, bank in enumerate((bank1, bank2)):
53	        pe.matmul(bank[:, 0:MINE], s["put2"][:, c], s["vald2"][:, c]).then_inc(sp, 1)
54	    v.wait_ge(sp, 4)
55	    v.tensor_copy(s["S1"][:], bank1[:, 0:MINE]).then_inc(dv, 1)
56	    v.tensor_tensor(heads(s["Rb"][:]), heads(bank1[:, 0:MINE]), over(s["et"], 1, HEAD), ALU.mult).then_inc(dv, 1)
57	    v.wait_ge(sp, 5)
58	    v.wait_ge(dv, 10)
59	    v.tensor_tensor(s["S2"][:], s["Rb"][:], bank2[:, 0:MINE], ALU.add).then_inc(dv, 1)
60	def inside(k, c, bank):
61	    s, pe = k.sb, k.pe
62	    pe.wait_ge(k.sem("ms.dv"), 8)
63	    for m in range(3):
64	        pe.matmul(bank[:, 128 * m : 128 * m + 128], s["valT"][:, m, 128 * c : 128 * c + 128], s["dskip"][:, m], start=(m == 0), stop=False, skip_group_check=True)
65	    for h in range(HEADS):
66	        mm = pe.matmul(bank[:, HEAD * h : HEAD * h + HEAD], s["E"][:, 6 * c + h], s["vald"][:, c, HEAD * h : HEAD * h + HEAD],
67	                       start=False, stop=(h == HEADS - 1), skip_group_check=True)
68	    mm.then_inc(k.sem("ms.pe"), 1)
69	def carried_pe(k, c, bank):
70	    k.pe.wait_ge(k.sem("ms.dv"), 11)
71	    k.pe.matmul(bank[:, 0:MINE], k.sb["getT"][:, 128 * c : 128 * c + 128], k.sb["S2" if c == 2 else "S1"][:]).then_inc(k.sem("ms.pe"), 1)
72	def carried_dve(k, c, bank):
73	    k.dve.wait_ge(k.sem("ms.pe"), 11 - 2 * c)
74	    k.dve.tensor_tensor(heads(k.sb["ysum"][:, c - 1]), heads(bank[:, 0:MINE]), over(k.sb["er"], c, HEAD), ALU.mult).then_inc(k.sem("ms.dv"), 1)
75	def carried(k, c, bank):
76	    carried_pe(k, c, bank)
77	    carried_dve(k, c, bank)
~~~

The order of residual24, values and gate in the changed schedule decides the repair. This read asks for the current lines from ssd.link to ssd.states in src/schedule.py.

~~~text
$ cat -n src/schedule.py | sed -n '76,124p'
76	    for x in (3, 4):
77	        m_conv.scale(k, x)
78	    m_conv.taps(k, 0)
79	    decay.fades(k, 4, b[7])
80	    m_conv.taps(k, 1)
81	    proj.gate(k, b[6], 2, "mn.dv", 2)
82	    gate.copy_z(k, 2, b[6])
83	    got = output.send_rows(k, y0)
84	    for x in (2, 3, 4):
85	        m_conv.taps(k, x)
86	    load_table(k, SILU)
87	    for x in range(5):
88	        m_conv.activate(k, x)
89	    ssd.link(k, b[7])
90	    proj.gate(k, b[6], 1, "mg.z", 1)
91	    gate.copy_z(k, 1, b[6])
92	    ssd.turn(k)
93	    ssd.values(k)
94	    k.pe.wait_ge(k.sem("mf.ac"), 16)
95	    m_output.residual24(k, b[0])
96	    proj.gate(k, b[6], 0, "mg.z", 2)
97	    gate.copy_z(k, 0, b[6])
98	    m_output.residual(k, b[3])
99	    k.sp.wait_ge(k.sem("mo.xp"), 1)
100	    k.sp.wait_ge(k.sem("mj.pe"), 9)
101	    stream.issue(k, pythia.L_PO, pythia.last(k)[0:2])
102	    gate.silu(k, 2)
103	    ssd.states(k, b[7], b[0])
104	    for c in (1, 0):
105	        gate.silu(k, c)
106	    ssd.inside(k, 2, b[4])
107	    ssd.carried(k, 2, b[7])
108	    gate.gate(k, 2, b[4])
109	    ssd.inside(k, 1, b[5])
110	    ssd.carried_pe(k, 1, b[0])
111	    ssd.inside(k, 0, b[3])
112	    gate.turn(k, 2, b[6])
113	    ssd.carried_dve(k, 1, b[0])
114	    on_rank0_wait(k, "un.rows", got)
115	    gate.send24(k)
116	    for c, bank, out in ((1, b[5], b[1]), (0, b[3], b[2])):
117	        gate.gate(k, c, bank)
118	        gate.turn(k, c, out)
119	    k.pe.wait_ge(k.sem("mg.out"), 1)
120	    m_output.last24(k, b[4])
121	    p_prep.gains(k)
122	    k.sp.wait_ge(k.sem("un.own"), 16)
123	    m_output.hand_over(k)
124	def pythia_layer(k, y1):
~~~

The lines showed carried_pe 1, ahead of inside 0 on PE, waiting for ms.dv 11, which DVE signals in states after residual's bank 3 read, so inside 0 is ordered. Does the run pass with values issued after residual24?

The message names DVE's copy to x24, src/mamba/output.py line 24, which reads bank 0 unordered with PE's states matmul into bank 0, src/mamba/ssd.py line 53. States holds PE for ms.dv 7: three increments in link, two for vald and two for vald2 in values. The change moved values to src/schedule.py line 93, ahead of residual24 at line 95, so DVE reaches the seventh increment before it reads bank 0. PE can then overwrite the bank. Before the change residual24 stood ahead of link, and ms.dv 7 followed the read. Issuing values after residual24 puts both x24 copies before the fourth and later increments on DVE and leaves the order on PE and ACT as it is.

~~~diff
--- a/src/schedule.py
+++ b/src/schedule.py
@@ -90,9 +90,9 @@
     proj.gate(k, b[6], 1, "mg.z", 1)
     gate.copy_z(k, 1, b[6])
     ssd.turn(k)
-    ssd.values(k)
     k.pe.wait_ge(k.sem("mf.ac"), 16)
     m_output.residual24(k, b[0])
+    ssd.values(k)
     proj.gate(k, b[6], 0, "mg.z", 2)
     gate.copy_z(k, 0, b[6])
     m_output.residual(k, b[3])
~~~

The kernel likely passes. The bank 0 conflict should go, because ms.dv 7 then follows both x24 copies on DVE. No cycle is expected, since PE's part of residual24 waits for mf.ac 16 and needs nothing from values.

~~~text
tile_stack_unet_mamba780_pythia1b.py: 35 modules, 1701 lines
Relative error of output 0 in the simulator: 2.764e-03
Relative error of output 1 in the simulator: 4.613e-03
Relative error of output 2 in the simulator: 5.408e-03
1 passed
~~~

The fix was run again with one part left out at a time (lines of the changed kernel):
- src/schedule.py:93: needed; without it: E   concourse.bass_interp.WorkerRaceCondition: Worker process crashed during simulation: 1 (exit code 1), 2 (exit code 1), 3 (exit code 1), 4 (exit code 1), 5 (exit code 1), 6 (exit code 1), 7 (exit c
- src/schedule.py:96: needed; without it: E   concourse.bass_interp.DeadlockException: Deadlock detected!
- src/unet/plan.py:51: needed; without it: E   concourse.bass_interp.WorkerRaceCondition: Worker process crashed during simulation: 1 (exit code 1), 2 (exit code 1), 3 (exit code 1), 4 (exit code 1), 5 (exit code 1), 6 (exit code 1), 7 (exit c

## Why

In src/unet/plan.py the change put warm at MA 26400, while selx, last in the pack of src/mamba/plan.py from MA 16992, ends at 26432. PE's first warm matmuls read the shared 32 bytes, and nothing ordered ACT's DMA write of selx after them; the first run reported this RaceCondition. With warm at 26432, the next run reported a PsumBankConflict on bank 0: values stood ahead of residual24 on DVE, so ms.dv 7 no longer held PE's states matmul until DVE's x24 copies had read the bank. With values after residual24 the check passed.

The first try slipped in forecasting a pass without following bank 0 from residual24 to states: the seventh ms.dv increment no longer followed that read.

Bank 0 conflicted with the seventh ms.dv increment ahead of DVE's x24 copies, and held with it after them.

Read before the verdict: src/schedule.py:1-80, src/mamba/plan.py:1-80, src/common/arena.py:1-60, src/unet/load.py:1-80, src/mamba/prep.py:1-70, src/unet/conv.py:1-80, src/common/exchange.py:1-60, src/mamba/proj.py:1-50, src/mamba/conv.py:1-60, src/mamba/norm.py:1-60.
